# Will this change to a Trainium2 kernel pass its check?

The kernel runs 4 model parts in a row (eva02, gmlpl, whispd, pythia410) on the 8 cores of one Trainium2 chip. It is written with Tile and Bass and kept as a source tree under src/, which a build step joins into one file. The check builds it, runs it in the instruction-level simulator with the race detector on, and compares the outputs with a reference. The source before the change passes.

## The change

~~~diff
--- a/src/schedule.py
+++ b/src/schedule.py
@@ -57,7 +57,7 @@
         eva.attend(env, pb)
         m.scatter(eb.part[:], a=16)
     with meet(env, "a", ea.st_all[:]) as m:
-        eva.gate(env, k, e, "a", idle=4)
+        eva.gate(env, k, e, "a")
         m.gather(ea.st_rows[:], STATS)
     wload.ffn_weights(env, w, stream, after=ea.ht)
     with meet(env, "b", eb.rows[:]) as m:
@@ -68,14 +68,14 @@
         m.scatter(ea.part[:], a=16)
     eva.gate(env, k, e, "b", [0])
     with meet(env, "a", ga.rows[:], env.y0[0:2]) as m:
-        eva.finish(env, k, e, "a", 2, idle=6)
+        eva.finish(env, k, e, "a", 2)
         gmlp.norm_rows(env, g, "a", ea.out)
         m.gather(ga.xn[:], SPREAD, a=16)
         m.gather(ea.out[:], TO_DRAM, a=16)
     eva.gate(env, k, e, "b", [1])
     gmlp.ahead(env, k, g)
     with meet(env, "a", ga.st_all[:]) as m:
-        gmlp.project_in(env, k, g, "a", main=False, idle=6)
+        gmlp.project_in(env, k, g, "a", main=False)
         m.gather(ga.st_rows[:], STATS)
     wenter.residual_rows(env, w)
     eva.store(env, ea)
@@ -84,12 +84,12 @@
         eva.gate(env, k, e, "b", [2])
         m.gather(eb.st_rows[:], STATS)
     with meet(env, "a", w.land[:, 0, :], ga.land[:]) as m:
-        gmlp.mix(env, k, g, "a", idle=4)
+        gmlp.mix(env, k, g, "a")
         m.scatter(g.part3[:], whisp.TO_OWNERS, a=wc.OWN)
         gmlp.partials(env, k, g, "a")
         m.scatter(ga.part[:], a=16)
     with meet(env, "a", w.xb[:]) as m:
-        whisp.enter_rows(env, k, w, g.bout, 0, idle=6)
+        whisp.enter_rows(env, k, w, g.bout, 0)
         m.gather(w.y1[:], whisp.TO_ALL)
     eva.pieces(env, len(env.fill.left))
     wload.output_weights(env, w, stream, "o")
@@ -112,7 +112,7 @@
         eva.pieces(env, len(env.fill.left))
         m.scatter(eb.part[:], a=16)
     with meet(env, "a", w.xn[:]) as m:
-        whisp.join(env, k, w, idle=6)
+        whisp.join(env, k, w)
         m.gather(w.xn2[:], whisp.TO_ALL)
     pload.values(env, q, stream, after=w.fm)
     pload.rows(env, q, stream)
@@ -120,20 +120,19 @@
     pythia.turn_keys(env, k, q, pcache.CHUNKS[:3])
     eva.columns(env, k, q.cols)
     pcache.clear(env, q)
-    with meet(env, "b", gb.rows[:], env.y0[2:5]) as m:
+    with meet(env, "b", gb.rows[:]) as m:
         eva.finish(env, k, e, "b", 1)
         gmlp.norm_rows(env, g, "b", eb.out)
         m.gather(gb.xn[:], SPREAD, a=16)
-        m.gather(eb.out[:], TO_DRAM, a=16)
     with meet(env, "a", w.land[:, 0, :]) as m:
-        whisp.feed_forward(env, k, w, idle=6)
+        whisp.feed_forward(env, k, w)
         m.scatter(w.pd[:], whisp.TO_OWNERS, a=wc.OWN)
-    eva.store(env, eb)
-    with meet(env, "b", gb.st_all[:]) as m:
+    with meet(env, "b", gb.st_all[:], env.y0[2:5]) as m:
         gmlp.project_in(env, k, g, "b", main=False)
         m.gather(gb.st_rows[:], STATS)
+        m.gather(eb.out[:], TO_DRAM, a=16)
     with meet(env, "a", w.y[:]) as m:
-        whisp.finish(env, k, w, idle=6)
+        whisp.finish(env, k, w)
         m.gather(w.y2own[:], whisp.TO_ALL)
     gmlp.project_main(env, k, g, "b")
     gmlp.norm_gate(env, k, g, "b")
@@ -147,9 +146,10 @@
     with meet(env, "b", gb.land[:]) as m:
         eva.pieces(env, len(env.fill.left))
         m.scatter(gb.part[:], a=16)
+    eva.store(env, eb)
     whisp.store(env, w)
     with meet(env, "a", q.y[:]) as m:
-        pythia.finish(env, k, q, idle=8)
+        pythia.finish(env, k, q, idle=3)
         m.gather(q.yown[:], whisp.TO_ALL)
     with meet(env, "b", env.y1[2:4]) as m:
         gmlp.finish(env, k, g, "b", eb.out, 1)
~~~

## Review

The change drops idle arguments in src/schedule.py and moves the gather of eb.out into the meeting that holds gb.st_all, with eva.store(env, eb) moved far later. Which order does src/schedule.py give up to line 80 before the change?

~~~text
$ cat -n src/schedule.py | sed -n '1,80p'
1	from concourse import mybir
2	from concourse.mybir import dt
3	from src.common.constants import Constants
4	from src.common.env import Env
5	from src.common.exchange import SPREAD, STATS, meet
6	from src.common.stream import Stream
7	from src.common.warm import Fill
8	from src.eva02 import config as ec
9	from src.eva02 import load as eload
10	from src.eva02 import steps as eva
11	from src.eva02.attention import Pipeline
12	from src.eva02.pieces import Pieces as EvaPieces
13	from src.eva02.plan import Plan as EvaPlan
14	from src.gmlpl import config as gc
15	from src.gmlpl import load as gload
16	from src.gmlpl import steps as gmlp
17	from src.gmlpl.pieces import Pieces as GmlpPieces
18	from src.gmlpl.plan import Plan as GmlpPlan
19	from src.pythia410 import cache as pcache
20	from src.pythia410 import config as pc
21	from src.pythia410 import load as pload
22	from src.pythia410 import steps as pythia
23	from src.pythia410.plan import Plan as PythiaPlan
24	from src.whispd import config as wc
25	from src.whispd import enter as wenter
26	from src.whispd import load as wload
27	from src.whispd import steps as whisp
28	from src.whispd.plan import Plan as WhispPlan
29	from src.whispd.source import Source
30	ZONES = (("const", 1792), ("front", 43520), ("main", 22528), ("wave_a", 33920), ("wave_b", 44288), ("side", 58496), ("link", 8192))
31	ORDERED = {mybir.EngineType.PE, mybir.EngineType.Activation, mybir.EngineType.DVE, mybir.EngineType.Pool}
32	TO_DRAM = "R (b a) d -> S b (R a) d"
33	def program(env, k, stream, e, g, w, q):
34	    ea, eb, ga, gb = e.w["a"], e.w["b"], g.w["a"], g.w["b"]
35	    pa, pb = Pipeline(env, e, k, "a", 2), Pipeline(env, e, k, "b", 2)
36	    e.cols2.clear(env)
37	    w.cols.clear(env)
38	    eload.first(env, e, stream)
39	    wload.mask(env, w)
40	    eload.second(env, e, stream)
41	    wload.source(env, w, stream)
42	    eva.project(env, k, e)
43	    eva.columns(env, k, e.cols2, w.cols)
44	    Source(env, w, k, env.fill)
45	    eload.third(env, e, stream)
46	    gload.weights(env, g, stream)
47	    with meet(env, "a", ea.land[:]) as m:
48	        eva.attend(env, pa)
49	        m.scatter(ea.part[:], a=16)
50	    k.select(env)
51	    with meet(env, "a", ea.rows[:]) as m:
52	        eva.attend(env, pb, 3)
53	        eva.own_rows(env, k, e, "a", pb)
54	        m.gather(ea.xn[:], SPREAD, a=16)
55	    wload.attention_weights(env, w, stream, after=ea.x1)
56	    with meet(env, "b", eb.land[:]) as m:
57	        eva.attend(env, pb)
58	        m.scatter(eb.part[:], a=16)
59	    with meet(env, "a", ea.st_all[:]) as m:
60	        eva.gate(env, k, e, "a", idle=4)
61	        m.gather(ea.st_rows[:], STATS)
62	    wload.ffn_weights(env, w, stream, after=ea.ht)
63	    with meet(env, "b", eb.rows[:]) as m:
64	        eva.own_rows(env, k, e, "b", 2)
65	        m.gather(eb.xn[:], SPREAD, a=16)
66	    with meet(env, "a", ea.land[:]) as m:
67	        eva.down(env, k, e, "a")
68	        m.scatter(ea.part[:], a=16)
69	    eva.gate(env, k, e, "b", [0])
70	    with meet(env, "a", ga.rows[:], env.y0[0:2]) as m:
71	        eva.finish(env, k, e, "a", 2, idle=6)
72	        gmlp.norm_rows(env, g, "a", ea.out)
73	        m.gather(ga.xn[:], SPREAD, a=16)
74	        m.gather(ea.out[:], TO_DRAM, a=16)
75	    eva.gate(env, k, e, "b", [1])
76	    gmlp.ahead(env, k, g)
77	    with meet(env, "a", ga.st_all[:]) as m:
78	        gmlp.project_in(env, k, g, "a", main=False, idle=6)
79	        m.gather(ga.st_rows[:], STATS)
80	    wenter.residual_rows(env, w)
~~~

The imports at line 5 of src/schedule.py name src/common/exchange.py as the home of meet, SPREAD and STATS. How does meet set semaphores and landing tiles for several destinations in one meeting?

~~~text
$ cat -n src/common/exchange.py | sed -n '1,80p'
1	from contextlib import contextmanager
2	from src.common.env import GROUPS
3	SCATTER = "R (S a) b n -> S (R a) b n"
4	SPREAD = "R (b a) n -> S (R a) b n"
5	STATS = "R p f -> S p R f"
6	class Meeting:
7	    def __init__(self, cc, dsts):
8	        self.cc, self.left = cc, list(zip(dsts, cc.sems))
9	    def send(self, src, **word):
10	        dst, sem = self.left.pop(0)
11	        inc = self.cc.remote_dma_broadcast_einops(dst, src, remote_sem=sem, **word)
12	        self.cc.wait_inc(sem, inc, acquire=[dst])
13	    def gather(self, src, pattern, **sizes):
14	        self.send(src, repeat=pattern, sizes=sizes or None)
15	    def scatter(self, src, pattern=SCATTER, **sizes):
16	        self.send(src, rearrange=pattern, sizes=sizes)
17	@contextmanager
18	def meet(env, stream, *dsts):
19	    with env.tc.collective(replica_groups=GROUPS, shared_outs=list(dsts), sems=len(dsts), stream=stream) as cc:
20	        yield Meeting(cc, dsts)
~~~

src/common/exchange.py pairs each send with the next destination and semaphore in order at lines 8 to 12, so eb.out still meets env.y0[2:5] in the changed meeting. The idle arguments are the main thing that the change drops or lowers in src/schedule.py. What do they do in src/eva02/steps.py?

~~~text
$ cat -n src/eva02/steps.py | sed -n '1,80p'
1	from concourse.mybir import ActivationFunctionType as Act
2	from src.common import shared_stats
3	from src.common.rows import turn_slots
4	from src.common.section import Section, wait
5	from src.common.warm import prime, warm
6	from src.eva02 import config as c
7	from src.eva02 import ffn, front, own
8	def project(env, k, p):
9	    pairs, a = env.arena.pairs, env.arena
10	    w, wb = p.w["a"], p.w["b"]
11	    with Section(env, "eva_front") as s:
12	        tabs = front.Tables(env, s, p, k)
13	        warm(env, s, k, 10)
14	        normed = front.norm(env, s, p, {1: tabs.expand, 2: tabs.columns})
15	        ready = front.turn(env, s, p, k, normed, tabs.done)
16	        raw, qraw = front.keys_queries(env, s, p, w, ready)
17	        kr = front.Rotation(env, s, p, p.raw[:], p.kk[:], slice(0, c.TOKENS), a.pair(2, front.HALF), p.turnsin[0][:])
18	        qa = front.Rotation(env, s, p, w.raw[:], w.q[:], slice(0, 256), a.bank(3, 256), p.turnsin[1][:, :256])
19	        qb = front.Rotation(env, s, p, wb.raw[:], wb.q[:], slice(256, 640), a.bank(1, 384), p.turnsin[0][:, :384])
20	        qa.swap(qraw, ready)
21	        kr.swap(raw, ready)
22	        qbraw = front.queries(env, s, p, wb, 0, raw, None)
23	        kr.cosine(raw, on_pool=True)
24	        qa.cosine(qraw)
25	        qa.sine()
26	        kr.sine()
27	        qa.add()
28	        kr.add()
29	        vdone = front.values(env, s, p, None, ready)
30	        qb.swap(qbraw)
31	        qb.cosine(qbraw)
32	        qb.sine(kr.done)
33	        qb.add()
34	        s.keep(kr.done, p.raw, p.kk)
35	        s.keep(qa.done, w.raw, w.q)
36	        s.keep(qb.done, wb.raw, wb.q)
37	        s.keep(s.now("pe"), p.ht, p.wk, p.wq, p.wv, p.rot, k.ident)
38	        s.keep(vdone, p.v, pairs[3], pairs[4])
39	        s.keep([qb.read, qbraw], pairs[0])
40	        s.keep([qa.read, qraw], pairs[1])
41	        s.keep(kr.read, pairs[2])
42	        s.keep(qb.done, *p.turnsin, p.cos, p.sin, p.cols.cols)
43	        s.keep(vdone, p.cols.cols, p.bq8)
44	def columns(env, k, *sets):
45	    with Section(env, "columns") as s:
46	        free = None
47	        for cols in sets:
48	            wait(env.nc.tensor, free)
49	            free = cols.turn(env, k.ident, s)
50	            s.keep(free, cols.cols, env.arena.pairs[3])
51	def pieces(env, n):
52	    if n:
53	        with Section(env, "pieces") as s:
54	            env.fill.put(s, n)
55	def attend(env, pipe, rounds=None):
56	    with Section(env, "eva_attend") as s:
57	        pipe.use(s)
58	        pipe.run(rounds) if rounds else pipe.finish()
59	def own_rows(env, k, p, wave, pair, idle=0):
60	    with Section(env, f"eva_own_{wave}") as s:
61	        warm(env, s, k, idle)
62	        own.after_attention(env, s, p, k, p.w[wave], pair if isinstance(pair, int) else pair.take()[0])
63	def gate(env, k, p, wave, slots=None, idle=0):
64	    w, pairs = p.w[wave], env.arena.pairs
65	    slots = range(w.n) if slots is None else slots
66	    with Section(env, f"eva_gate_{wave}") as s:
67	        warm(env, s, k, idle)
68	        ready = None
69	        if 0 in slots:
70	            ready = turn_slots(env, s, k, w.rows, w.ht, (4, 5, 6), p.cols2, "g_m", "b_m", (1, 3, 5))
71	            s.keep(ready[-3:], pairs[2], pairs[3])
72	            s.keep(ready, p.cols2.cols)
73	        prime(env, s, k, Act.Silu)
74	        used = {}
75	        for i in slots:
76	            used[i] = ffn.gate_slot(env, s, p, k, w, i, i % 2, ready if i == slots[0] else None, used.get(i - 2, [None])[0])
77	        if w.n - 1 in slots:
78	            t = shared_stats.turn_out(env, s, k, w.hst, w.st_rows, 6, used[w.n - 1][1], ready)
79	            s.keep(t, pairs[3])
80	def down(env, k, p, wave, slots=None, idle=0):
~~~

The prior result shows warm called with idle in the eva steps, imported at line 5 from src/common/warm.py. What does warm do on the engines with PSUM memory, and what happens when its count is zero?

~~~text
$ cat -n src/common/warm.py | sed -n '1,27p'
1	from src.common.section import wait
2	BANK = 7
3	def warm(env, s, k, n):
4	    if not n:
5	        return None
6	    from_ident = k.ident[:].unsqueeze(1).to_broadcast([128, 4, 128])
7	    wait(env.nc.tensor, s.bank7)
8	    for _ in range(n):
9	        mm = env.nc.tensor.matmul(env.arena.bank(BANK), lhsT=k.ident[:], rhs=from_ident, start=True, stop=True)
10	    t = s.pe(mm)
11	    s.keep(t, k.ident, *env.arena.homes([BANK]))
12	    return t
13	def prime(env, s, k, func):
14	    s.keep(s.act(env.nc.scalar.activation(out=k.prime[:], in_=k.ones[:, :1], func=func)), k.prime, k.ones)
15	class Fill:
16	    def __init__(self, env):
17	        self.env, self.left = env, []
18	    def add(self, work):
19	        self.left.append(work)
20	    def put(self, s, n=1):
21	        found = bool(self.left)
22	        for _ in range(min(n, len(self.left))):
23	            wait(self.env.nc.tensor, s.bank7)
24	            t = self.left.pop(0)(s)
25	            s.bank7 = [s.bank7, t]
26	            s.keep(t, *self.env.arena.homes([BANK]))
27	        return found
~~~

The moved gather reads eb.out and writes env.y0[2:5], and line 30 of src/schedule.py names a link zone. Which lines of src/ place tiles in the link zone or name y0 or out?

~~~text
$ grep -rnE 'link|\.y0|\.y1\b|\.out\b' src
src/gmlpl/output.py:28:    a = s.dve(nc.vector.tensor_copy(w.out[:, 0:384], ps[:, 0, :]))
src/gmlpl/output.py:30:    b = s.act(nc.scalar.copy(w.out[:, 384:768], ps[:, 1, :]))
src/gmlpl/output.py:31:    s.keep([a, b], w.out, env.arena.pairs[pair])
src/gmlpl/plan.py:18:        t = a["link"].take
src/gmlpl/plan.py:25:        self.cols = Columns(env, a["link"], "g", 6, vec)
src/gmlpl/plan.py:37:        self.out = t(f"g_out_{w}", [c.OWN, c.D])
src/gmlpl/steps.py:66:    env.nc.sync.dma_start(out=env.outs[1][rows, :].rearrange("(i p) d -> i p d", p=128), in_=env.y1[w.tiles[0]:w.tiles[-1] + 1])
src/schedule.py:30:ZONES = (("const", 1792), ("front", 43520), ("main", 22528), ("wave_a", 33920), ("wave_b", 44288), ("side", 58496), ("link", 8192))
src/schedule.py:70:    with meet(env, "a", ga.rows[:], env.y0[0:2]) as m:
src/schedule.py:72:        gmlp.norm_rows(env, g, "a", ea.out)
src/schedule.py:74:        m.gather(ea.out[:], TO_DRAM, a=16)
src/schedule.py:93:        m.gather(w.y1[:], whisp.TO_ALL)
src/schedule.py:96:    gmlp.finish(env, k, g, "a", ea.out, 1)
src/schedule.py:98:    with meet(env, "a", w.mg[:], env.y1[0:2]) as m:
src/schedule.py:101:        m.gather(ga.out[:], TO_DRAM, a=16)
src/schedule.py:123:    with meet(env, "b", gb.rows[:], env.y0[2:5]) as m:
src/schedule.py:125:        gmlp.norm_rows(env, g, "b", eb.out)
src/schedule.py:127:        m.gather(eb.out[:], TO_DRAM, a=16)
src/schedule.py:154:    with meet(env, "b", env.y1[2:4]) as m:
src/schedule.py:155:        gmlp.finish(env, k, g, "b", eb.out, 1)
src/schedule.py:156:        m.gather(gb.out[:], TO_DRAM, a=16)
src/schedule.py:162:    env.y0 = nc.dram_tensor("y0_all", [ec.SLOTS, 128, ec.D], dt.bfloat16)
src/schedule.py:163:    env.y1 = nc.dram_tensor("y1_all", [gc.TILES, 128, gc.D], dt.bfloat16)
src/whispd/plan.py:52:        self.y1 = t("w_y1", [c.OWN, c.D])
src/whispd/enter.py:7:    rows = env.y0[0:2].rearrange("s (r two) d -> (s r) two d", two=2)
src/whispd/enter.py:15:    a = s.dve(nc.vector.tensor_copy(p.y1[:, 0:384], ps[:, 0, :]))
src/whispd/enter.py:17:    b = s.act(nc.scalar.copy(p.y1[:, 384:768], ps[:, 1, :]))
src/whispd/enter.py:18:    s.keep([a, b], p.y1, env.arena.pairs[pair])
src/eva02/plan.py:63:        self.out = env.arena["link"].take(f"e_out_{w}", [own, c.D])
src/eva02/steps.py:108:        env.nc.sync.dma_start(out=env.outs[0][t * 128:(t + 1) * 128, :], in_=env.y0[i])
src/eva02/own.py:32:        out.append(s.dve(nc.vector.tensor_tensor(out=halves(w.out[:])[:, h, :], in0=ps[:, h, :], in1=halves(w.x1[:])[:, h, :], op=Alu.add)))
src/eva02/own.py:33:    s.keep(out[-1], w.x1, w.out, env.arena.pairs[pair])
src/eva02/attention.py:125:            self.out(i)
~~~

Named hazards: first, semaphores of stream "b" with two destinations in another meeting; second, eb.out in link read later by the gather; third, tiles or waits that warm alone kept; fourth, the sync queue with the moved store. Where does lib/concourse define the collective?

~~~text
$ grep -rnE 'def (collective|tile_critical|remote_dma_broadcast_einops|wait_inc|shared_outs|alloc_semaphore)|class .*Collective' lib/concourse
(library or docs, not printed)
~~~

link appears in the grep of src/ at the lines of both plans and src/schedule.py line 30 alone, and src/gmlpl/plan.py line 18 takes from it. Which tiles of src/gmlpl/plan.py lie in link and in the wave zones, and does any of them cover eb.out?

~~~text
$ cat -n src/gmlpl/plan.py | sed -n '1,46p'
1	from concourse import bass
2	from src.common.arena import BF16, F32
3	from src.common.columns import Columns
4	from src.common.norm import NormBuffers, STATS
5	from src.gmlpl import config as c
6	class Plan:
7	    def __init__(self, env, k):
8	        a, s = env.arena, env.src
9	        t = a["front"].take
10	        env.gmlp_weights = a["front"].at
11	        self.win = t("g_win", [128, c.KT, 2, c.CH])
12	        self.wout = t("g_wout", [128, c.CK, c.D])
13	        self.wpos = t("g_wpos", [128, c.TILES, c.TOKENS])
14	        self.wt = t("g_wt", [128, c.TILES, c.TOKENS])
15	        self.gs = t("g_gs", [128, c.CH])
16	        self.bs = t("g_bs", [128, c.CH])
17	        self.v = [t(f"g_v{i}", [128, c.CH]) for i in range(c.TILES)]
18	        t = a["link"].take
19	        self.bv = t("g_bv", [1, c.CH])
20	        self.bpos = t("g_bpos", [1, c.TOKENS])
21	        self.bout = t("g_bout", [1, c.D])
22	        me = env.rank_on(env.nc.sync)
23	        vec = [(n, s("gmlpl_" + n + "0"), 128) for n in ("g_a", "b_a")]
24	        vec += [("b_u", env.ins["gmlpl_b_in0"][bass.ds(me * c.CH, c.CH)], 128)]
25	        self.cols = Columns(env, a["link"], "g", 6, vec)
26	        for w in c.WAVES:
27	            a["wave_" + w].rewind()
28	        self.w = {w: Wave(env, a["wave_" + w], k, w) for w in c.WAVES}
29	        self.part3 = a["wave_a"].take("g_part3", [96, c.D])
30	class Wave:
31	    def __init__(self, env, zone, k, w):
32	        t, n = zone.take, len(c.WAVES[w])
33	        self.name, self.tiles, self.n = w, c.WAVES[w], n
34	        self.tokens = slice(self.tiles[0] * 128, self.tiles[-1] * 128 + 128)
35	        self.part = t(f"g_part_{w}", [128, n, c.D])
36	        self.xn = t(f"g_xn_{w}", [c.OWN, c.D])
37	        self.out = t(f"g_out_{w}", [c.OWN, c.D])
38	        self.ln = NormBuffers(zone, f"g_ln_{w}", c.OWN, c.D, k.power)
39	        self.rows = t(f"g_rows_{w}", [128, n, c.D])
40	        self.ht = t(f"g_ht_{w}", [128, c.KT, n * 128])
41	        self.land = t(f"g_land_{w}", [128, n, c.D])
42	        self.u = t(f"g_u_{w}", [128, c.CK, n * 128])
43	        self.vst = t(f"g_vst_{w}", [128, n, STATS], F32)
44	        self.st_rows = t(f"g_str_{w}", [n * STATS, 128], F32)
45	        self.st_all = t(f"g_sta_{w}", [n * STATS, 8, 128], F32)
46	        self.mv = t(f"g_mv_{w}", [128, n, 2], F32)
~~~

project_in and mix of the gmlp half lose their idle argument in half "a", and project_in of half "b" now shares a meeting with the moved gather. What do the sections of src/gmlpl/steps.py keep, in particular eb.out?

~~~text
$ cat -n src/gmlpl/steps.py | sed -n '1,66p'
1	from concourse.mybir import ActivationFunctionType as Act
2	from src.common import shared_stats
3	from src.common.rows import turn_slots
4	from src.common.section import Section
5	from src.common.warm import prime, warm
6	from src.gmlpl import config as c
7	from src.gmlpl import enter, output, project, spatial
8	def ahead(env, k, p):
9	    pairs = env.arena.pairs
10	    with Section(env, "gmlp_ahead") as s:
11	        t = p.cols.turn(env, k.ident, s)
12	        s.keep(t, pairs[3], p.cols.cols)
13	        done = spatial.turn_positions(env, s, p, k, (4, 5))
14	        s.keep(done[-2:], pairs[2])
15	def norm_rows(env, p, wave, x):
16	    with Section(env, f"gmlp_enter_{wave}") as s:
17	        s.keep(enter.norm_own(env, s, p.w[wave], x[:c.OWN, :c.D]), x)
18	def project_in(env, k, p, wave, idle=0, main=True):
19	    w, pairs = p.w[wave], env.arena.pairs
20	    with Section(env, f"gmlp_in_{wave}") as s:
21	        warm(env, s, k, idle)
22	        ready = turn_slots(env, s, k, w.rows, w.ht, (4, 5, 6), p.cols, "g_a", "b_a", (1, 3, 5))
23	        s.keep(ready, p.cols.cols)
24	        s.keep(ready[-3:], pairs[2], pairs[3])
25	        prime(env, s, k, Act.Gelu_apprx_tanh)
26	        st, used = project.gate_half(env, s, p, k, w, ready)
27	        s.keep(used, pairs[0])
28	        t = shared_stats.turn_out(env, s, k, w.vst, w.st_rows, 6, st, ready)
29	        s.keep(t, pairs[3])
30	        if main:
31	            s.keep(project.main_half(env, s, p, w, (2, 3, 4), ready), pairs[1], pairs[2])
32	def project_main(env, k, p, wave):
33	    with Section(env, f"gmlp_main_{wave}") as s:
34	        s.keep(project.main_half(env, s, p, p.w[wave], (2, 3, 4)), *env.arena.pairs[1:3])
35	def norm_gate(env, k, p, wave):
36	    w = p.w[wave]
37	    with Section(env, f"gmlp_norm_{wave}") as s:
38	        done, mv = shared_stats.collect(env, s, k, w.st_all, w.mv, w.n, 6, c.EPS)
39	        s.keep(done, env.arena.pairs[3])
40	        spatial.norm_gate(env, s, p, w, mv)
41	def mix(env, k, p, wave, idle=0):
42	    w, pairs = p.w[wave], env.arena.pairs
43	    with Section(env, f"gmlp_mix_{wave}") as s:
44	        warm(env, s, k, idle)
45	        ps_done, mv = shared_stats.collect(env, s, k, w.st_all, w.mv, w.n, 6, c.EPS)
46	        s.keep(ps_done, pairs[3])
47	        warm(env, s, k, 9)
48	        normed = spatial.norm_gate(env, s, p, w, mv)
49	        mixed = spatial.mix(env, s, p, k, w, (4, 5, 6), normed, ps_done)
50	        s.keep(mixed, pairs[2], pairs[3], w.u)
51	        if wave == "a":
52	            t = output.partial(env, s, p, w, slice(1, 192, 2), 96, 0, p.part3, mixed)
53	            s.keep(t, p.part3)
54	def partials(env, k, p, wave):
55	    w = p.w[wave]
56	    with Section(env, f"gmlp_partials_{wave}") as s:
57	        for i in range(w.n):
58	            t = output.partial(env, s, p, w, slice(i * 128, (i + 1) * 128), 128, 1 - i, w.part[:, i, :], [None] * c.CK)
59	            s.keep(t, w.part)
60	def finish(env, k, p, wave, x, pair):
61	    with Section(env, f"gmlp_out_{wave}") as s:
62	        output.own_rows(env, s, p, k, p.w[wave], x[:c.OWN, :c.D], pair)
63	        s.keep(s.now("pe"), x)
64	def store(env, w):
65	    rows = slice(w.tokens.start, w.tokens.stop)
66	    env.nc.sync.dma_start(out=env.outs[1][rows, :].rearrange("(i p) d -> i p d", p=128), in_=env.y1[w.tiles[0]:w.tiles[-1] + 1])
~~~

project_in and mix in gmlp call warm and then their own work, and gmlp tiles of wave_b follow a rewind at line 27 of src/gmlpl/plan.py while e_out_b stays in link. lib/concourse/tile.py line 2266 holds collective. How does it take semaphores for a stream and order two meetings of one stream?

~~~text
$ cat -n lib/concourse/tile.py | sed -n '2266,2345p'
(library or docs, not printed)
~~~

src/eva02/own.py writes out at line 32 and keeps it at line 33, and finish of half "a" loses its idle argument of 6. What else does the function around these lines wait for and keep?

~~~text
$ cat -n src/eva02/own.py | sed -n '1,34p'
1	from concourse.mybir import AluOpType as Alu
2	from src.common.norm import row_apply, row_stats
3	from src.common.own import sum_rows
4	from src.common.section import wait
5	from src.common.warm import warm
6	from src.eva02 import config as c
7	def halves(t):
8	    return t.rearrange("p (h n) -> p h n", h=2)
9	def after_attention(env, s, p, k, w, pair, free=None):
10	    nc = env.nc
11	    ps = env.arena.pair(pair, 512, w.own)
12	    ticks = sum_rows(env, s, k, ps, w.land, w.own, w.n, 16, bias=p.brow[0][:], residual=w.xo, free=free)
13	    s.keep(ticks[-1], w.land, w.xo, p.brow[0], k.picks[16][0], k.ident, k.ones)
14	    warm(env, s, k, 6)
15	    t = row_stats(env, s, w.ln, [(ps[:, h, :], ticks[h]) for h in range(2)], c.EPS)
16	    for h in range(2):
17	        wait(nc.scalar, w.ln.read[h])
18	        copied = s.act(nc.scalar.copy(w.x1[:, h * 512:(h + 1) * 512], ps[:, h, :]))
19	    done = row_apply(env, s, w.ln, w.xn[:], w.x1[:], [t, copied])
20	    s.keep(copied, env.arena.pairs[pair])
21	    s.keep(done, w.xn, w.x1)
22	    return done, copied
23	def after_ffn(env, s, p, k, w, pair, free=None):
24	    nc = env.nc
25	    ps = env.arena.pair(pair, 512, w.own)
26	    ticks = sum_rows(env, s, k, ps, w.land, w.own, w.n, 16, bias=p.brow[1][:], free=free)
27	    s.keep(ticks[-1], w.land, p.brow[1], k.picks[16][0], k.ones)
28	    warm(env, s, k, 8)
29	    out = []
30	    for h in range(2):
31	        wait(nc.vector, ticks[h])
32	        out.append(s.dve(nc.vector.tensor_tensor(out=halves(w.out[:])[:, h, :], in0=ps[:, h, :], in1=halves(w.x1[:])[:, h, :], op=Alu.add)))
33	    s.keep(out[-1], w.x1, w.out, env.arena.pairs[pair])
34	    return out
~~~

The collective text at line 2337 of lib/concourse/tile.py speaks of a ring of slots per context, each meeting taking the next. How is a slot taken again while an earlier count on it is still to be waited for, as eva.store(env, eb) would do late?

~~~text
$ cat -n lib/concourse/tile.py | sed -n '2345,2424p'
(library or docs, not printed)
~~~

The comment at lines 2422 to 2424 of lib/concourse/tile.py has the ready signal wait for arrivals announced before it, both on its own slots and on those that the preceding collective of the same key took, with an exception for slots which that collective settled; own.py keeps waits and tiles without idle. Does the rest of that function wait for arrivals, readers of shared_outs or anything that a later read of the old slot needs?

~~~text
$ cat -n lib/concourse/tile.py | sed -n '2422,2501p'
(library or docs, not printed)
~~~

Unless the groups are HBM pairs, the shared_outs go as releases, with the shared_ins, into the first signal at line 2487 of lib/concourse/tile.py; line 2489 hands it wait_slots. By the comment at lines 2422 to 2424, that signal waits for arrivals announced so far on a retaken slot, settled slots of the preceding collective excepted; the ring's size and the encoding of a late reader's wait were not printed. eva.store(env, eb) therefore stays open there. Does the changed kernel pass on the checks that these lines support?

## Verdict

1. The change drops warm matmuls, moves the eb.out gather and env.y0[2:5] from the gb.rows meeting to the gb.st_all meeting, and moves eva.store(env, eb) behind gb.land.
2. Idle: warm (src/common/warm.py 3 to 12) returns no tick at zero. src/eva02/own.py 26 to 33 marks and keeps its own accesses; finish of "b" already ran with no idle argument. No examined consumer takes the tick that warm returns.
3. Pairing: src/common/exchange.py 10 pops destinations in order, so gb.st_rows meets gb.st_all and eb.out meets y0[2:5].
4. Source bytes: e_out_b lies in link (src/eva02/plan.py 63). The rewind in src/gmlpl/plan.py 27 touches the wave zones. The gmlp norm and finish keep x; src/eva02/own.py 32 writes out, so the later gather likely finds it unchanged.
5. Order: wait_inc acquires y0 before eva.store reads it, and the store still follows the gather in the program. The store is now traced later, ahead of whisp.store, and likely blocks nothing needed.
6. Weightiest risk, open: slots are dealt in another order and the store reads its count after more meetings. src lines do not give the ring size; by the comment at lib/concourse/tile.py 2422 to 2424 a signal that retakes a slot waits for the arrivals announced on it so far, settled slots of the preceding collective excepted, so a race is unlikely.

Forecast: passes.

## The check

~~~text
tile_stack_eva02_gmlpl_whispd_pythia410.py: 50 modules, 2448 lines
Relative error of output 0 in the simulator: 5.332e-03
Relative error of output 1 in the simulator: 6.440e-03
Relative error of output 2 in the simulator: 7.941e-03
Relative error of output 3 in the simulator: 8.376e-03
1 passed
~~~

## What the pass rests on

The run passed with relative errors below 9e-3 on the four outputs. The order that the moved gather rests on is that eva.store(env, eb) is traced after the meeting that writes env.y0[2:5]. How does the simulator treat a read of DRAM bytes that nothing has written?

~~~text
$ grep -rnE 'uninit|potentially conflicting|fill_nan|nan_fill|poison' lib/concourse/bass_interp.py
(library or docs, not printed)
~~~

The order of src/schedule.py after the change decides where the store can be put back. At which lines do the moved gather, the meeting of gb.st_all and eva.store(env, eb) stand now?

~~~text
$ grep -rnE 'eva.store|TO_DRAM|gb.st_all|whisp.store|feed_forward' src/schedule.py
32:TO_DRAM = "R (b a) d -> S b (R a) d"
74:        m.gather(ea.out[:], TO_DRAM, a=16)
81:    eva.store(env, ea)
101:        m.gather(ga.out[:], TO_DRAM, a=16)
128:        whisp.feed_forward(env, k, w)
130:    with meet(env, "b", gb.st_all[:], env.y0[2:5]) as m:
133:        m.gather(eb.out[:], TO_DRAM, a=16)
149:    eva.store(env, eb)
150:    whisp.store(env, w)
156:        m.gather(gb.out[:], TO_DRAM, a=16)
~~~

Lines 1276 to 1315 of lib/concourse/bass_interp.py build a list to_poison with the byte 0xFF, which line 1322 hands to parallel_assign; lines 130, 133 and 149 of src/schedule.py hold the meeting, the gather and the store. Which lines of that simulator file reject values that are not finite, or test them in a DMA?

~~~text
$ grep -rnE 'isnan|isfinite|require_finite|nonfinite|non-finite|contains NaN' lib/concourse/bass_interp.py
(library or docs, not printed)
~~~

The earlier grep pointed at lines 1271 to 1323 of lib/concourse/bass_interp.py for the fill at allocation. Which memories are in the list that is filled, and does it take DRAM tensors such as env.y0?

~~~text
$ cat -n lib/concourse/bass_interp.py | sed -n '1266,1324p'
(library or docs, not printed)
~~~

Those lines put 0xFF into the memories that they allocate, other than the Pointer kind (arrays served in place are left alone, and an odd core reuses its pair's shared HBM buffer), and the finite grep gave require_finite at lines 5033 and 5137 without its check; whether env.y0 is in the list stays open. Does the kernel fail when eva.store(env, eb) returns to its old place ahead of the meeting with env.y0[2:5]?

The change moves the gather of eb.out to line 133 and traces eva.store(env, eb) after it, at line 149, so that the acquire of env.y0[2:5] makes the store wait for arrivals. The patch puts the store back directly before the meeting at line 130. Its DMA then comes before the send to env.y0[2:5] in program order, has no earlier write to wait for, and reads DRAM rows that no gather has filled; with 0xFF bytes there, bfloat16 values are NaN.

~~~diff
--- a/src/schedule.py
+++ b/src/schedule.py
@@ -127,6 +127,7 @@
     with meet(env, "a", w.land[:, 0, :]) as m:
         whisp.feed_forward(env, k, w)
         m.scatter(w.pd[:], whisp.TO_OWNERS, a=wc.OWN)
+    eva.store(env, eb)
     with meet(env, "b", gb.st_all[:], env.y0[2:5]) as m:
         gmlp.project_in(env, k, g, "b", main=False)
         m.gather(gb.st_rows[:], STATS)
@@ -146,7 +147,6 @@
     with meet(env, "b", gb.land[:]) as m:
         eva.pieces(env, len(env.fill.left))
         m.scatter(gb.part[:], a=16)
-    eva.store(env, eb)
     whisp.store(env, w)
     with meet(env, "a", q.y[:]) as m:
         pythia.finish(env, k, q, idle=3)
~~~

The kernel likely builds and then fails in the simulator with a read of unwritten env.y0 bytes by the store's DMA, reported as uninitialized or as NaN, on output 0; a deadlock is unlikely.

~~~text
tile_stack_eva02_gmlpl_whispd_pythia410.py: 50 modules, 2448 lines
E   concourse.bass_interp.WorkerFailure: Worker process crashed during simulation: 1 (exit code 1), 2 (exit code 1), 3 (exit code 1), 4 (exit code 1), 5 (exit code 1), 6 (exit code 1), 7 (exit code 1), 8 (exit code 1)
E   Worker 1 raised bass_rust.NonfiniteError: y0_all has 131072 nan elements, 100%
E   caused by RuntimeError: in instruction I-2921: OpDebugInfo(OpDebugInfoData { op_name: None, tensorizer_id: None, filename: Some("tile_stack_eva02_gmlpl_whispd_pythia410.py"), lineno: Some(1380), bass_funcname: Some("eva02_steps__store"), kernel_name: Some("test_tile_stack_eva02_gmlpl_whispd_pythia410:timed_kernel"), 
E   (The other workers' errors are in this exception's `raised`, and on stderr.)
1 failed
~~~

## Why

In the changed src/schedule.py, the gather of eb.out into env.y0[2:5] stands at line 133, in the meeting with gb.st_all, and eva.store(env, eb), which reads rows of env.y0, is traced after it, at line 149. In src/common/exchange.py, send passes the destination to wait_inc as acquire. With the store alone put back ahead of that meeting, the run failed: worker 1 raised NonfiniteError in eva02_steps__store, reporting 131072 nan elements, 100%, in y0_all. That run bears out the trace order of gather and store; no run isolates the acquire, the dropped idle arguments or the new dealing of semaphore slots. In these runs, the store traced after the gather that fills its env.y0 rows held, and the store traced ahead of it failed.

Read before the verdict: src/schedule.py:1-80, src/common/exchange.py:1-80, src/eva02/steps.py:1-80, src/common/warm.py:1-27, src/gmlpl/plan.py:1-46, src/gmlpl/steps.py:1-66, lib/concourse/tile.py:2266-2345, src/eva02/own.py:1-34, lib/concourse/tile.py:2345-2424, lib/concourse/tile.py:2422-2501.
